# Will this change to a Trainium2 kernel pass its check?

The kernel runs 3 model parts in a row (ast, owsm, falcon3) on the 8 cores of one Trainium2 chip. It is written with Tile and Bass and kept as a source tree under src/, which a build step joins into one file. The check builds it, runs it in the instruction-level simulator with the race detector on, and compares the outputs with a reference. The source before the change passes.

## The change

~~~diff
--- a/src/ast/config.py
+++ b/src/ast/config.py
@@ -2,8 +2,8 @@
 Q, HALF = 320, 40
 ROOT = 256
 Q_TILES = ((0, 120), (120, 120), (240, 80))
-LOADS = [("a0down2", "a1down0"), ("in3", "merge3")]
+GRANTS = [(6.4, 2.8, 1.7, 1.4), (6.2, 3.0, 1.3, 1.7)]
 EXCHANGES = ["scatter_a0A", "scatter_a0B", "a0h", "a0p", "gather_a1a", "gather_a1b", "scatter_a1A", "scatter_a1B", "a1h", "a1p", "y0"]
 TURN_BANKS, OUT_BANKS, BACK_BANKS, UP_BANKS, BIAS_BANK, WARM_BANK = (4, 5), (0, 1), (4, 5), (2, 3, 6, 7), 7, 6
-WARM_NORM, WARM_GATHER, WARM_SCATTER, WARM_FEED = 10, (5, 9), 4, 5
+WARM_NORM, WARM_GATHER, WARM_SCATTER, WARM_FEED = 10, (5, 9), 4, 8
 
--- a/src/ast/feed.py
+++ b/src/ast/feed.py
@@ -1,6 +1,6 @@
 from concourse import mybir
 from src.ast import norm
-from src.ast.config import BACK_BANKS, FF, KT, LAYERS, OUT_BANKS, TURN_BANKS, UP_BANKS, WARM_FEED
+from src.ast.config import BACK_BANKS, FF, KT, LAYERS, GRANTS, OUT_BANKS, TURN_BANKS, UP_BANKS, WARM_FEED
 from src.common import warm
 from src.common.feed import Feed
 ACT = mybir.ActivationFunctionType
@@ -12,5 +12,5 @@
         return lambda m: w[:, k % 4, 128 * m:128 * m + 128]
     feed = Feed(s, f"a{l}", KT, FF // 128, (UP_BANKS, OUT_BANKS, BACK_BANKS), up, down, (f"a{l}up2", f"a{l}down2"), f"a{l}b_up", f"a{l}b_down")
     warm.keep(s, TURN_BANKS[0], WARM_FEED)
-    return feed.run(norm.feed_forward(s, l, halves), ACT.Gelu_apprx_tanh, each, l == LAYERS - 1, meanwhile)
+    return feed.run(norm.feed_forward(s, l, halves), ACT.Gelu_apprx_tanh, each, GRANTS[l][2:], l == LAYERS - 1, meanwhile)
 
--- a/src/ast/layer.py
+++ b/src/ast/layer.py
@@ -1,16 +1,16 @@
 from src.ast import attend, feed, first, norm, output, project
-from src.ast.config import LOADS
+from src.ast.config import GRANTS
 def run(s, l, x, halves, others, each):
     if l == 0:
         ready, relayed = first.run(s, halves, others[0])
     else:
         got = norm.attention(s, l, x, halves)
+        s.stream.grant(GRANTS[l][0], s.exchange.left(f"gather_a{l}b"))
         others[0]()
         folded, biases = project.prepare(s, l)
-        s.stream.allow(LOADS[l][0], s.pe.last())
         ready, relayed = project.keys_and_queries(s, l, got, folded, biases), project.relay(s, got)
     arrived = attend.run(s, l, ready, relayed)
-    s.stream.allow(LOADS[l][1], s.exchange.left(f"scatter_a{l}B"))
+    s.stream.grant(GRANTS[l][1], s.exchange.left(f"scatter_a{l}B"))
     others[1]()
     out = output.run(s, l, arrived)
     return feed.run(s, l, out, others[2], each)
--- a/src/common/feed.py
+++ b/src/common/feed.py
@@ -7,10 +7,11 @@
         self.up, self.down, self.used, self.bias_down = up, down, used, bias_down
         for i, b in enumerate(self.up_banks):
             hidden.open_bank(s, b, bias_up, 128 * (ht // 2) * (i % 2), ht // 2, lambda lo: s.rows.pick(bias_up, T, lo))
-    def run(self, ready, function, each, last=False, meanwhile=None):
+    def run(self, ready, function, each, grants, last=False, meanwhile=None):
         s, a, kt, ht, n = self.s, self.s.a, self.kt, self.ht, self.ht // 2
         arrived, free = s.exchange.pair(self.name + "h", a["hpeer"][:, 0:kt, :], a["hmine"][:, 0:kt, :], ready)
         s.free.give("hmine", free)
+        s.stream.grant(grants[0], s.exchange.left(self.name + "h"))
         if meanwhile:
             meanwhile()
         s.free.take(s.act, of=["hidt"])
@@ -33,6 +34,7 @@
             s.pe.wait(active[2 + k // n])
             part.add(self.down(k), a["hidt"][:, ht + k, :], last=k == ht - 1)
         arrived = part.send(self.name + "p")
+        s.stream.grant(grants[1], s.exchange.left(self.name + "p"))
         for k in range(1, ht - 2):
             product.add(self.down(k), a["hidt"][:, k, :])
         s.pe.wait(arrived)
--- a/src/common/setup.py
+++ b/src/common/setup.py
@@ -8,6 +8,7 @@
 from src.common.vectors import Columns, Rows
 from src.falcon3 import plan as falcon_plan
 from src.owsm import plan as owsm_plan
+from src.owsm import positions
 def begin(s):
     nc, a, ins = s.nc, s.a, s.ins
     landed = first.load(s)
@@ -27,6 +28,7 @@
     s.stream.allow("a0qkv")
     s.own = Loads(s.tc, "own")
     s.own.start(nc.sync.dma_start(out=a["y_bf"][0:T, 0:768], in_=ins["ast_x"][bass.ds(s.core(s.sp) * T, T), :]))
+    s.hankel = positions.load(s)
     s.stream.allow("a0up2")
     return landed
 def rest(s):
@@ -39,6 +41,6 @@
     s.free.give("y_bf", s.own)
     s.rows = Rows(s, "rows", s.sp, ast_plan.rows(ins) + owsm_plan.rows(ins), s.pe.last())
     s.qrows.more(s.sp, owsm_plan.projection_rows(ins))
-    s.stream.allow(ast_config.LOADS[0][0])
+    s.stream.grant(ast_config.GRANTS[0][0] - s.stream.limit / 1e6)
     s.cols += [Columns(s, s.sp, 1, owsm_plan.columns(ins) + owsm_plan.taps(ins), owsm_plan.BIAS16, 16), Columns(s, s.sp, 2, owsm_plan.merge_taps(ins) + falcon_plan.columns(ins))]
 
--- a/src/common/stream.py
+++ b/src/common/stream.py
@@ -1,6 +1,7 @@
+import math
 from src.common import arena
 from src.common.order import Loads
-LANES, SHORT = 3, 2048
+LANES, SHORT = 4, 2048
 class Piece:
     def __init__(self, name, shape, parts, late=False):
         self.name, self.shape, self.parts, self.late = name, shape, parts, late
@@ -11,32 +12,46 @@
 class Stream:
     def __init__(self, tc, sp, pe, touch, pieces):
         self.nc, self.sp, self.pe, self.touch, self.pieces = tc.nc, sp, pe, touch, pieces
-        self.lanes = [Loads(tc, f"lane{i}") for i in range(LANES)]
+        self.lanes, self.turn = [Loads(tc, f"lane{i}") for i in range(LANES)], 0
         self.index = {p.name: i for i, p in enumerate(pieces)}
-        self.next, self.limit, self.gates, self.marks, self.used, self.tile, self.landed = 0, 0, {}, {}, [], {}, {}
-        at, live = arena.RING, []
+        self.limit, self.at, self.gates, self.marks, self.used, self.tile, self.landed = 0, 0, [], {}, [], {}, {}
+        at, live, self.todo = arena.RING, [], []
         for i, p in enumerate(pieces):
             if at + p.bytes > arena.END:
                 at = arena.RING
             p.at, at = at, at + p.bytes
             p.need = max((j + 1 for j, q in live if q.at < p.at + p.bytes and p.at < q.at + q.bytes), default=0)
             live = [(j, q) for j, q in live if j >= p.need] + [(i, p)]
-    def allow(self, last, *marks):
-        self.gates[self.limit] = marks
-        self.limit = self.index[last] + 1
+            for where, src in p.parts:
+                self.todo.append((p, where, src, 2 * math.prod(src.shape)))
+        self.todo.reverse()
+    def allow(self, last):
+        behind = self.index[last] + 1
+        self.limit = self.at + sum(n for p, _, _, n in self.todo if self.index[p.name] < behind)
+        self.run()
+    def grant(self, mb, *marks):
+        self.gates.append((self.limit, marks))
+        self.limit += mb * 1e6
         self.run()
     def run(self):
-        while self.next < self.limit and self.pieces[self.next].need <= len(self.used):
-            p, lane = self.pieces[self.next], self.lanes[self.next % LANES]
-            self.sp.wait(lane.all(), *self.gates.pop(self.next, ()), *self.used[p.need - 1:p.need] if p.need else ())
-            t = self.tile[p.name] = self.touch(self.nc.alloc_sbuf_tensor_at("w_" + p.name, p.shape, arena.BF, offset=p.at))
-            for where, src in p.parts:
-                lane.start(self.nc.sync.dma_start(out=t[where], in_=src, max_dma_last_dim=SHORT))
-            self.landed[p.name] = lane.all()
-            self.next += 1
+        while self.todo:
+            p, where, src, n = self.todo[-1]
+            if self.at + n / 2 > self.limit or p.need > len(self.used):
+                return
+            self.todo.pop()
+            if p.name not in self.tile:
+                self.tile[p.name], self.landed[p.name] = self.nc.alloc_sbuf_tensor_at("w_" + p.name, p.shape, arena.BF, offset=p.at), {}
+            lane = self.lanes[self.turn % LANES]
+            self.sp.wait(lane.all(), *self.used[p.need - 1:p.need] if p.need else ())
+            while self.gates and self.gates[0][0] <= self.at + n / 2:
+                self.sp.wait(*self.gates.pop(0)[1])
+            lane.start(self.nc.sync.dma_start(out=self.touch(self.tile[p.name])[where], in_=src, max_dma_last_dim=SHORT))
+            self.landed[p.name][lane] = lane.all()
+            self.turn, self.at = self.turn + 1, self.at + n
     def get(self, name, *lines):
+        assert all(p.name != name for p, _, _, _ in self.todo), name
         for line in lines or (self.pe,):
-            line.wait(self.landed[name])
+            line.wait(*self.landed[name].values())
         return self.touch(self.tile[name])
     def done(self, name, mark):
         last = self.index[name]
--- a/src/owsm/config.py
+++ b/src/owsm/config.py
@@ -1,11 +1,11 @@
 D, KT, XT, FF = 1024, 8, 6, 1024
 TAPS, MERGE_TAPS = 5, 3
 WIN, EDGE = 82, 3
-LOADS = ("mdown1", "fdown0")
+GRANTS = (8.0, 5.3, 2.4, 0.9)
 EXCHANGES = ["gather_oa", "gather_ob", "edges", "scatter_o", "oh", "op"]
 TURN_BANKS, UNIT_BANKS, GATE_BANKS, UNIT_TURN_BANKS, BIAS_BANK = (4, 5), (2, 3), (0, 1), (6, 7), 7
 CONV_BANKS, LOC_BANKS, ATT_BANKS, MERGE_BANKS = (0, 1), (2, 3), (4, 5), ((6, 7), (0, 1))
 FLIP_BANKS = (2, 3)
 SUM_BANKS, BACK_BANKS, UP_BANKS, WARM_BANK = (2, 3), (4, 5), (0, 1, 6, 7), 4
-WARM_NORM, WARM_MLP = 3, 5
+WARM_NORM, WARM_MLP = 10, 8
 
--- a/src/owsm/layer.py
+++ b/src/owsm/layer.py
@@ -1,13 +1,13 @@
 from src.owsm import attend, edges, local, merge, mlp, norm, output, project, unit
-from src.owsm.config import LOADS
+from src.owsm.config import GRANTS
 def attention(s, halves, clean, y0):
     after = [mark for mark, _ in halves]
     got, hloc = norm.run(s, halves)
+    s.stream.grant(GRANTS[0], s.exchange.left("gather_ob"))
     x_ready = norm.residual(s, after)
     folded, biases = project.prepare(s)
     cleared = project.clear(s)
     unit_marks, gate = unit.project(s, hloc)
-    s.stream.allow(LOADS[0], unit_marks[0])
     centred = unit.centre(s, unit_marks)
     ready = project.keys_and_queries(s, got, folded, biases, cleared)
     relayed = project.relay(s, got)
@@ -17,7 +17,7 @@
     s.dve.wait(clean, s.toeplitz)
     extended = []
     arrived = attend.run(s, ready, relayed, {6: lambda: extended.append(edges.extend(s, edges_got))})
-    s.stream.allow(LOADS[1], s.exchange.left("scatter_o"))
+    s.stream.grant(GRANTS[1], s.exchange.left("scatter_o"))
     y0.arrive()
     return arrived, extended[0], x_ready
 def branches(s, arrived, extended, x_ready, taps):
--- a/src/owsm/mlp.py
+++ b/src/owsm/mlp.py
@@ -2,7 +2,7 @@
 from src.common import norm, warm
 from src.common.arena import T
 from src.common.feed import Feed
-from src.owsm.config import BACK_BANKS, D, FF, KT, SUM_BANKS, TURN_BANKS, UP_BANKS, WARM_BANK, WARM_MLP
+from src.owsm.config import BACK_BANKS, D, FF, KT, GRANTS, SUM_BANKS, TURN_BANKS, UP_BANKS, WARM_BANK, WARM_MLP
 ALU, ACT = mybir.AluOpType, mybir.ActivationFunctionType
 def normed(s, halves):
     nc, a, x = s.nc, s.a, s.a["x"][0:T]
@@ -31,5 +31,5 @@
         return lambda m: w[:, k % 4, 128 * m:128 * m + 128]
     feed = Feed(s, "o", KT, FF // 128, (UP_BANKS, SUM_BANKS, BACK_BANKS), up, down, ("mup1", "mdown1"), "b_mup", "b_mdown")
     warm.keep(s, WARM_BANK, WARM_MLP)
-    return [mark for mark, _ in feed.run(normed(s, halves), ACT.Silu, lambda b, mark: None, last=True)]
+    return [mark for mark, _ in feed.run(normed(s, halves), ACT.Silu, lambda b, mark: None, GRANTS[2:], last=True)]
 
--- a/src/schedule.py
+++ b/src/schedule.py
@@ -36,19 +36,18 @@
         s.nc.sync.dma_start(out=out[:, :], in_=self.rows[:, :], max_dma_last_dim=512, cond=s.core(s.sp) == 0)
 def ast(s):
     x, halves = s.a["x"], setup.begin(s)
-    clean, made, hankel = [], [], []
+    clean, made = [], []
     def own():
         s.dve.wait(s.own)
         clean.append(edges.clear(s))
     def first():
         setup.rest(s)
-        hankel.append(positions.load(s))
     def diagonals(l):
         for i, c in enumerate(s.cols[1:] if l == 0 else ()):
             c.turn(s.ident, ast_config.TURN_BANKS[i])
         made.append(taps.build(s, l, ast_config.LAYERS))
     def bias():
-        s.toeplitz = positions.flip(s, hankel[0])
+        s.toeplitz = positions.flip(s, s.hankel)
     def nothing():
         pass
     for l in range(ast_config.LAYERS):
~~~

## Review

The change rewrites the weight stream in src/common/stream.py from whole pieces to single parts over four lanes, with byte grants in place of named gates. Which lines of the unchanged file set the ring places, the need counts, the waits on freed pieces and the done marks?

~~~text
$ cat -n src/common/stream.py | sed -n '1,60p'
1	from src.common import arena
2	from src.common.order import Loads
3	LANES, SHORT = 3, 2048
4	class Piece:
5	    def __init__(self, name, shape, parts, late=False):
6	        self.name, self.shape, self.parts, self.late = name, shape, parts, late
7	        self.bytes = arena.size(shape, arena.BF)
8	def by_rows(name, src):
9	    k = src.shape[0] // 128
10	    return Piece(name, [128, k, src.shape[1]], [((slice(None), j), src[128 * j:128 * j + 128, :]) for j in range(k)])
11	class Stream:
12	    def __init__(self, tc, sp, pe, touch, pieces):
13	        self.nc, self.sp, self.pe, self.touch, self.pieces = tc.nc, sp, pe, touch, pieces
14	        self.lanes = [Loads(tc, f"lane{i}") for i in range(LANES)]
15	        self.index = {p.name: i for i, p in enumerate(pieces)}
16	        self.next, self.limit, self.gates, self.marks, self.used, self.tile, self.landed = 0, 0, {}, {}, [], {}, {}
17	        at, live = arena.RING, []
18	        for i, p in enumerate(pieces):
19	            if at + p.bytes > arena.END:
20	                at = arena.RING
21	            p.at, at = at, at + p.bytes
22	            p.need = max((j + 1 for j, q in live if q.at < p.at + p.bytes and p.at < q.at + q.bytes), default=0)
23	            live = [(j, q) for j, q in live if j >= p.need] + [(i, p)]
24	    def allow(self, last, *marks):
25	        self.gates[self.limit] = marks
26	        self.limit = self.index[last] + 1
27	        self.run()
28	    def run(self):
29	        while self.next < self.limit and self.pieces[self.next].need <= len(self.used):
30	            p, lane = self.pieces[self.next], self.lanes[self.next % LANES]
31	            self.sp.wait(lane.all(), *self.gates.pop(self.next, ()), *self.used[p.need - 1:p.need] if p.need else ())
32	            t = self.tile[p.name] = self.touch(self.nc.alloc_sbuf_tensor_at("w_" + p.name, p.shape, arena.BF, offset=p.at))
33	            for where, src in p.parts:
34	                lane.start(self.nc.sync.dma_start(out=t[where], in_=src, max_dma_last_dim=SHORT))
35	            self.landed[p.name] = lane.all()
36	            self.next += 1
37	    def get(self, name, *lines):
38	        for line in lines or (self.pe,):
39	            line.wait(self.landed[name])
40	        return self.touch(self.tile[name])
41	    def done(self, name, mark):
42	        last = self.index[name]
43	        for i in range(len(self.used), last + 1):
44	            if i == last or not self.pieces[i].late:
45	                self.marks.setdefault(i, mark)
46	        while len(self.used) in self.marks:
47	            self.used.append(max([self.marks[len(self.used)], *self.used[-1:]], key=lambda m: m[1]))
48	        self.run()
~~~

Lines 17 to 23 place pieces in a ring with a need count, line 31 waits on the used mark, lines 41 to 48 release in order. Which lines of src/common/order.py define Loads, its start, its all mark and how wait reduces several marks on one semaphore?

~~~text
$ cat -n src/common/order.py | sed -n '1,80p'
1	class Line:
2	    def __init__(self, tc, eng, name):
3	        self.eng, self.sem, self.n, self.seen = eng, tc.alloc_semaphore(name), 0, {}
4	    def step(self, inst):
5	        inst.then_inc(self.sem, 1)
6	        self.n += 1
7	        return self, self.n
8	    def last(self):
9	        return self, self.n
10	    def unseen(self, *marks):
11	        out = []
12	        for by, n in marks:
13	            if n > self.seen.get(by, 0):
14	                self.seen[by] = n
15	                out.append((by, n))
16	        return out
17	    def wait(self, *marks):
18	        for by, n in self.unseen(*marks):
19	            self.eng.wait_ge(by.sem, n)
20	class Loads:
21	    def __init__(self, tc, name):
22	        self.sem, self.n = tc.alloc_semaphore(name), 0
23	    def start(self, dma):
24	        dma.then_inc(self.sem, 16)
25	        self.n += 16
26	    def all(self):
27	        return self, self.n
28	class Arrival:
29	    def __init__(self, handle):
30	        self.handle, self.sem, self.n = handle, handle.sem, 0
31	    def add(self, n):
32	        self.n += n
33	        return self, self.n
34	class Credits:
35	    def __init__(self):
36	        self.users = {}
37	    def take(self, *lines, of):
38	        for name in of:
39	            marks = self.users.pop(name, ())
40	            for line in lines:
41	                line.wait(*marks)
42	    def give(self, name, *marks):
43	        self.users[name] = [*self.users.get(name, ()), *marks]
~~~

Line.wait skips counts already seen, and Loads counts 16 per start, so a lane mark is a plain threshold. The change also moves positions.load into begin. Which loads, waits and allow limits surround that place in src/common/setup.py?

~~~text
$ cat -n src/common/setup.py | sed -n '1,50p'
1	from src.ast import config as ast_config
2	from src.ast import first
3	from src.ast import plan as ast_plan
4	from src.common import consts, norm
5	import concourse.bass as bass
6	from src.common.arena import T
7	from src.common.order import Loads
8	from src.common.vectors import Columns, Rows
9	from src.falcon3 import plan as falcon_plan
10	from src.owsm import plan as owsm_plan
11	def begin(s):
12	    nc, a, ins = s.nc, s.a, s.ins
13	    landed = first.load(s)
14	    s.table("natural_log_exp")
15	    for c, eps in ((norm.EPS, 1e-5), (norm.EPS6, 1e-6)):
16	        s.act.wait(s.dve.step(nc.vector.memset(a["stats"][:, c:c + 1], eps)))
17	    ones = s.dve.step(nc.vector.memset(a["raw"][:, 0, :], 1.0))
18	    zeroed, s.zeroed = consts.fill(s, s.dve, "qrows"), consts.fill(s, s.dve, "rows")
19	    s.ident = consts.identity(s, ones)
20	    for part in (a["vrow"][:], a["qt"][:, 0, :], a["qt"][:, 1, 0:320], a["kt"][:, 1, :]):
21	        s.filled = s.pool.step(nc.gpsimd.memset(part, 0.0))
22	    s.core(s.pe)
23	    s.pe.wait(s.ident)
24	    s.cols = [Columns(s, s.act, 0, ast_plan.columns(ins), ast_plan.BIAS16)]
25	    s.act.wait(s.filled)
26	    s.qrows = Rows(s, "qrows", s.sp, ast_plan.projection_rows(ins), zeroed)
27	    s.stream.allow("a0qkv")
28	    s.own = Loads(s.tc, "own")
29	    s.own.start(nc.sync.dma_start(out=a["y_bf"][0:T, 0:768], in_=ins["ast_x"][bass.ds(s.core(s.sp) * T, T), :]))
30	    s.stream.allow("a0up2")
31	    return landed
32	def rest(s):
33	    nc, a, ins = s.nc, s.a, s.ins
34	    s.dve.wait(s.filled)
35	    s.flip = consts.flip(s)
36	    s.core(s.pool)
37	    s.pool.wait(s.own.all())
38	    s.own = s.pool.step(nc.gpsimd.tensor_copy(a["x"][0:T, 0:768], a["y_bf"][0:T, 0:768]))
39	    s.free.give("y_bf", s.own)
40	    s.rows = Rows(s, "rows", s.sp, ast_plan.rows(ins) + owsm_plan.rows(ins), s.pe.last())
41	    s.qrows.more(s.sp, owsm_plan.projection_rows(ins))
42	    s.stream.allow(ast_config.LOADS[0][0])
43	    s.cols += [Columns(s, s.sp, 1, owsm_plan.columns(ins) + owsm_plan.taps(ins), owsm_plan.BIAS16, 16), Columns(s, s.sp, 2, owsm_plan.merge_taps(ins) + falcon_plan.columns(ins))]
~~~

Where in src/ are the stream, the hankel and toeplitz tensors, the exchange marks, the pieces and the touch function defined or used?

~~~text
$ grep -rnE 'stream\.|hankel|def left|def touch|Piece\(|by_rows\(|late=|positions\.|Stream\(' src
src/schedule.py:39:    clean, made, hankel = [], [], []
src/schedule.py:45:        hankel.append(positions.load(s))
src/schedule.py:51:        s.toeplitz = positions.flip(s, hankel[0])
src/schedule.py:68:        s.stream = Stream(tc, s.sp, s.pe, a.touch, pieces)
src/common/arena.py:32:    plan([("mixn", [P, 672], BF)], FIXED["send"][0]), plan([("psend", [P, 8, T], BF)], FIXED["spare"][0]), plan([("toeplitz", [P, 2, 1152], BF)], OWSM["pair"][0]), plan([("hankel", [P, 2, 1152], BF)], OWSM["mtaps"][0] + 7680),
src/common/arena.py:51:    def touch(self, tensor):
src/common/feed.py:26:        s.stream.done(self.used[0], done[-1])
src/common/feed.py:40:        s.stream.done(self.used[1], product.mark)
src/common/stream.py:5:    def __init__(self, name, shape, parts, late=False):
src/common/stream.py:8:def by_rows(name, src):
src/common/stream.py:10:    return Piece(name, [128, k, src.shape[1]], [((slice(None), j), src[128 * j:128 * j + 128, :]) for j in range(k)])
src/common/setup.py:27:    s.stream.allow("a0qkv")
src/common/setup.py:30:    s.stream.allow("a0up2")
src/common/setup.py:42:    s.stream.allow(ast_config.LOADS[0][0])
src/common/exchange.py:27:    def left(self, name):
src/owsm/output.py:10:    marks = hidden.add_banks(s, ATT_BANKS, 4, lambda k, m: s.stream.get(f"oo{k // 4}")[:, k % 4, 128 * m:128 * m + 128], [recv[:, k, :] for k in range(KT)], n=WIN)
src/owsm/output.py:11:    s.stream.done("oo1", marks[-1])
src/owsm/layer.py:10:    s.stream.allow(LOADS[0], unit_marks[0])
src/owsm/layer.py:20:    s.stream.allow(LOADS[1], s.exchange.left("scatter_o"))
src/owsm/mlp.py:28:        return s.stream.get(f"mup{k // 4}")[:, k % 4, 128 * m:128 * m + 128]
src/owsm/mlp.py:30:        w = s.stream.get(f"mdown{k // 4}")
src/owsm/project.py:8:    nc, v, w = s.nc, s.dve, s.stream.get("oqkv", s.pe, s.dve)
src/owsm/project.py:26:    nc, a, pe, w = s.nc, s.a, s.pe, s.stream.get("oqkv")
src/owsm/project.py:63:        (b, j0, n), w = ((6, 0, 4), (7, 4, 1))[i], s.stream.get("oqkv")
src/owsm/project.py:76:            s.stream.done("oqkv", used)
src/owsm/unit.py:11:        return s.stream.get(f"in{k // 2}")[:, k % 2, at:at + n]
src/owsm/unit.py:24:    s.stream.done("in3", marks[-1])
src/owsm/merge.py:31:        w, rhs = s.stream.get(f"merge{k // 4}"), a["merged"][:, k, :]
src/owsm/merge.py:35:                s.stream.done(f"merge{k // 4}", s.pe.step(mm))
src/owsm/merge.py:39:    s.stream.done(f"merge{order[-1] // 4}", product.mark)
src/owsm/plan.py:6:    return [by_rows(f"{name}{i}", src[rows * i:rows * i + rows, :]) for i in order]
src/owsm/plan.py:9:    return ([Piece("oqkv", [128, 3, 8, 128], qkv, late=True)] + matrix(ins, "in", "in", 256, range(4)) + matrix(ins, "out", "out", 512, range(2))
src/owsm/local.py:22:    marks = hidden.add_banks(s, LOC_BANKS, 4, lambda k, m: s.stream.get(f"out{k // 4}")[:, k % 4, 128 * m:128 * m + 128], [a["gated"][:, k, :] for k in range(KT)], ready, WIN)
src/owsm/local.py:23:    s.stream.done("out1", marks[-1])
src/owsm/positions.py:10:        loads.start(s.nc.sync.dma_start(out=s.a["hankel"][:, h, :], in_=bass.AP(tensor=src.tensor, offset=src.offset, ap=[[1, P], [1, WIDTH]])))
src/owsm/positions.py:18:        s.dve.wait(s.pe.step(nc.tensor.matmul(a.bank(b, PART), a["flip"][:], a["hankel"][:, h, at:at + PART], start=True, stop=True)))
src/ast/first.py:65:        s, a, pe, w = self.s, self.s.a, self.s.pe, self.s.stream.get("a0qkv")
src/ast/output.py:7:    wa, wb = s.stream.get(f"a{l}oA"), s.stream.get(f"a{l}oB")
src/ast/output.py:15:    s.stream.done(f"a{l}oB", product.mark)
src/ast/layer.py:10:        s.stream.allow(LOADS[l][0], s.pe.last())
(57 lines in all)
~~~

setup.py lines 27 to 30 show the limit a0qkv, the own load and the limit a0up2, line 42 raises the limit again in rest, and src/common/arena.py line 32 places hankel at the start of mtaps plus 7680 bytes. What lies in those bytes, where do RING and END fall, and what does touch do?

~~~text
$ cat -n src/common/arena.py | sed -n '1,70p'
1	from concourse import mybir
2	BF, F32 = mybir.dt.bfloat16, mybir.dt.float32
3	BASE, END = 16512, 229344
4	P, T, C = 128, 80, 8
5	def size(shape, dtype):
6	    n = 1
7	    for d in shape[1:]:
8	        n *= d
9	    return -(-n * (2 if dtype == BF else 4) // 32) * 32
10	def plan(entries, at):
11	    out = {}
12	    for name, shape, dtype in entries:
13	        out[name] = (at, shape, dtype)
14	        at += size(shape, dtype)
15	    return out, at
16	FIXED, AT = plan([
17	    ("ident", [P, P], BF), ("flip", [P, P], BF), ("cols", [P, 384], F32), ("cols16", [P, 32], BF), ("rows", [P, 1024], BF), ("qrows", [P, 640], BF),
18	    ("stats", [P, 64], F32), ("small", [P, 64], F32), ("roots", [P, 16], BF), ("rootb", [P, 2, 320], BF), ("biases", [P, 16], F32), ("x", [P, 1024], F32), ("y_bf", [P, 1024], BF),
19	    ("xhat", [P, 1024], BF), ("xmine", [P, 8 * T], BF), ("hmine", [P, 8, T], BF), ("yt", [P, 8, T], BF), ("hall", [P, C, 6 * T], BF), ("send", [P, 672], BF),
20	    ("hpeer", [P, 8, T], BF), ("precv", [P, 8, T], BF), ("recv", [P, C * 84], BF), ("vrow", [P, 192], BF), ("hidt", [P, 24, T], BF), ("spare", [P, 640], BF),
21	], BASE)
22	ATTEND, ATTEND_END = plan([
23	    ("hallk", [P, 6, C * T], BF), ("qt", [P, 2, 640], BF), ("kt", [P, 2, 640], BF), ("v", [P, 5, 192], BF), ("prob", [P, 3, 640], BF), ("probt", [P, 2, 5, P], BF),
24	], AT)
25	OWSM, OWSM_END = plan([
26	    ("hloc", [P, 8, T], BF), ("aext", [P, 8, 82], BF), ("uext", [P, 8, 86], BF), ("edge", [P, 2, 40], BF), ("edges", [P, 10, 2, 40], BF),
27	    ("valid", [P, 96], BF), ("pick", [P, 2, 96], BF), ("gated", [P, 8, 82], BF), ("pair", [P, 16, 82], BF), ("merged", [P, 16, T], BF),
28	    ("taps", [P, 40, P], BF), ("mtaps", [P, 48, P], BF),
29	], ATTEND_END)
30	OVER = [
31	    plan([("raw", [P, 2, P], F32)], FIXED["hidt"][0]), plan([("u32", [P, 1024], F32)], FIXED["hidt"][0]), plan([("biased", [P, 2, 640], F32)], FIXED["hidt"][0]),
32	    plan([("mixn", [P, 672], BF)], FIXED["send"][0]), plan([("psend", [P, 8, T], BF)], FIXED["spare"][0]), plan([("toeplitz", [P, 2, 1152], BF)], OWSM["pair"][0]), plan([("hankel", [P, 2, 1152], BF)], OWSM["mtaps"][0] + 7680),
33	    plan([("stage", [P, 3, P], BF)], OWSM["gated"][0]), plan([("xall", [P, 5, 768], BF)], OWSM["pair"][0]), plan([("xhats", [P, 5, 768], BF)], ATTEND["v"][0]),
34	    plan([("fall", [P, C, 8 * T], BF), ("fh", [P, 16, 96], BF), ("fsilu", [P, 2, 384], F32), ("fhid", [P, 8, 96], BF)], ATTEND["hallk"][0]),
35	    plan([("fpart", [P, 2048], BF), ("fgot", [P, C, 256], BF), ("fres", [P, 256], BF), ("ffin", [P, 256], BF), ("fout", [P, C, 256], BF)], OWSM["taps"][0]),
36	]
37	RING = OWSM_END
38	PLAN = FIXED | ATTEND | OWSM
39	for over, _ in OVER:
40	    PLAN = PLAN | over
41	assert FIXED["hidt"][0] + size([P, 1280], F32) <= AT and OVER[-2][1] <= ATTEND_END and OVER[-1][1] <= OWSM_END
42	class Arena:
43	    def __init__(self, tc):
44	        self.nc = tc.nc
45	        self.slab = self.nc.alloc_sbuf_tensor("arena", [P, (END - self.nc.sbuf_base) // 2 - 64], BF)
46	        self.psum = self.nc.alloc_psum_tensor("banks", [P, 8, 512], F32)
47	        self.t = {name: self.nc.alloc_sbuf_tensor_at(name, shape, dtype, offset=at) for name, (at, shape, dtype) in PLAN.items()}
48	        self.touched = {}
49	    def __getitem__(self, name):
50	        return self.touch(self.t[name])
51	    def touch(self, tensor):
52	        return self.touched.setdefault(tensor.name, tensor)
53	    def bank(self, b, width, n=1):
54	        return self.psum[:, b:b + n, 0:width] if n > 1 else self.psum[:, b, 0:width]
55	    def bank_bf(self, b, width):
56	        return self.psum[:, b, 0:width // 2].bitcast(BF)
~~~

hankel holds the last 4608 bytes of mtaps, xall ends 7680 bytes after pair, and touch records the tensor by name and returns it; END is 229344 and RING is OWSM_END. Every new grant but one carries an exchange.left mark: which engine issues and increments that mark in src/common/exchange.py?

~~~text
$ cat -n src/common/exchange.py | sed -n '1,75p'
1	from concourse.replica_groups import get_hbm_peer
2	from src.common.order import Arrival
3	CORES = [list(range(8))]
4	class Exchange:
5	    def __init__(self, s, handle, names):
6	        self.s, self.cc = s, handle
7	        self.got = {n: Arrival(handle.sems[2 * i]) for i, n in enumerate(names)}
8	        self.sent = {n: Arrival(handle.sems[2 * i + 1]) for i, n in enumerate(names)}
9	    def _send(self, name, out, in_, after, how):
10	        nc, got, sent = self.s.nc, self.got[name], self.sent[name]
11	        self.s.pool.wait(*after)
12	        inc = self.cc.remote_dma_broadcast_einops(out, in_, remote_sem=got.handle, local_sem=sent.handle, **how)
13	        return got.add(inc), sent.add(nc.gpsimd.remote_dma_broadcast_local_sem_inc)
14	    def gather(self, name, out, in_, pattern, after):
15	        return self._send(name, out, in_, after, {"repeat": pattern})
16	    def scatter(self, name, out, in_, pattern, after):
17	        return self._send(name, out, in_, after, {"rearrange": pattern})
18	    def pair(self, name, out, in_, after):
19	        g, got, sent = self.s.nc.gpsimd, self.got[name], self.sent[name]
20	        marks = self.s.pool.unseen(*after)
21	        for arm in g.switch_core_id(n=128):
22	            peer = get_hbm_peer(arm.pa)
23	            for by, n in marks:
24	                g.wait_ge(by.sem, n)
25	            g.remote_dma(out, in_, got.sem, sent.sem, pid=peer.peer_pid, routing_id=peer.peer_routing_id, dma_engine_mask=peer.peer_dma_mask)
26	        return got.add(16), sent.add(16)
27	    def left(self, name):
28	        return self.sent[name], self.sent[name].n
29	    def settle(self):
30	        self.s.pool.wait(*[(e, e.n) for e in (*self.sent.values(), *self.got.values()) if e.n])
~~~

exchange.py lines 9 to 26 send from pool and record the mark on emission, so a left mark names an earlier send. The byte grants now bear on whether each get finds its piece issued: which pieces do the plans list?

~~~text
$ grep -rnE 'Piece\(|by_rows|matrix\(|def weights|def pieces|pieces|qkv =|^D, |^FF|FF =|LAYERS =|LAYERS,.*=|\["(qkv|in|out|up|down)' src
src/schedule.py:67:        pieces = ast_plan.pieces(ins) + owsm_plan.pieces(ins) + falcon_plan.pieces(ins)
src/schedule.py:68:        s.stream = Stream(tc, s.sp, s.pe, a.touch, pieces)
src/common/stream.py:8:def by_rows(name, src):
src/common/stream.py:10:    return Piece(name, [128, k, src.shape[1]], [((slice(None), j), src[128 * j:128 * j + 128, :]) for j in range(k)])
src/common/stream.py:12:    def __init__(self, tc, sp, pe, touch, pieces):
src/common/stream.py:13:        self.nc, self.sp, self.pe, self.touch, self.pieces = tc.nc, sp, pe, touch, pieces
src/common/stream.py:15:        self.index = {p.name: i for i, p in enumerate(pieces)}
src/common/stream.py:18:        for i, p in enumerate(pieces):
src/common/stream.py:29:        while self.next < self.limit and self.pieces[self.next].need <= len(self.used):
src/common/stream.py:30:            p, lane = self.pieces[self.next], self.lanes[self.next % LANES]
src/common/stream.py:44:            if i == last or not self.pieces[i].late:
src/owsm/config.py:1:D, KT, XT, FF = 1024, 8, 6, 1024
src/owsm/unit.py:10:    def weights(k, at, n):
src/owsm/plan.py:1:from src.common.stream import Piece, by_rows
src/owsm/plan.py:4:def matrix(ins, name, key, rows, order):
src/owsm/plan.py:6:    return [by_rows(f"{name}{i}", src[rows * i:rows * i + rows, :]) for i in order]
src/owsm/plan.py:7:def pieces(ins):
src/owsm/plan.py:8:    qkv = [((ALL, i), ins["owsm_w_" + n][:, :].rearrange("(k p) n -> p k n", p=128)) for i, n in enumerate("qkv")]
src/owsm/plan.py:9:    return ([Piece("oqkv", [128, 3, 8, 128], qkv, late=True)] + matrix(ins, "in", "in", 256, range(4)) + matrix(ins, "out", "out", 512, range(2))
src/owsm/plan.py:10:            + matrix(ins, "oo", "o", 512, range(2)) + matrix(ins, "merge", "merge", 512, (2, 3, 0, 1)) + matrix(ins, "mup", "mup", 512, range(2))
src/owsm/plan.py:11:            + matrix(ins, "mdown", "mdown", 512, range(2)))
src/ast/config.py:1:LAYERS, D, KT, FF = 2, 768, 6, 1536
src/ast/plan.py:2:from src.common.stream import Piece, by_rows
src/ast/plan.py:4:def pieces(ins):
src/ast/plan.py:8:        out.append(Piece(f"a{l}qkv", [128, KT, 576], parts))
src/ast/plan.py:10:        out.append(Piece(f"a{l}oA", [128, 4, D], [((ALL, g), wo[0:128, g]) for g in range(4)]))
src/ast/plan.py:11:        out.append(Piece(f"a{l}oB", [128, 4, D], [((slice(64, 128), g), wo[128:192, g]) for g in range(4)]))
src/ast/plan.py:12:        out += [by_rows(f"a{l}up{i}", ins["ast_w_up"][l, 256 * i:256 * i + 256, :]) for i in range(3)]
src/ast/plan.py:13:        out += [by_rows(f"a{l}down{i}", ins["ast_w_down"][l, 512 * i:512 * i + 512, :]) for i in range(3)]
src/falcon3/plan.py:1:from src.common.stream import by_rows
src/falcon3/plan.py:3:def pieces(ins):
src/falcon3/plan.py:5:        return by_rows(f"{name}{i}", ins["falcon3_w_" + key][n * i:n * i + n, :])
~~~

The piece lists of ast and owsm were shown, with oqkv alone printed as late; falcon3 pieces go through by_rows and were not sized. Open hazards: a get before its bytes are granted, ring reuse, hankel against earlier tenants, SP order, warm counts. What falcon pieces exist, in which order?

~~~text
$ cat -n src/falcon3/plan.py | sed -n '1,30p'
1	from src.common.stream import by_rows
2	from src.falcon3.config import ORDER
3	def pieces(ins):
4	    def rows(name, key, n, i):
5	        return by_rows(f"{name}{i}", ins["falcon3_w_" + key][n * i:n * i + n, :])
6	    out = [rows(n, n, 512, k // 4) for k in ORDER[::4] for n in ("gate", "up")]
7	    return out + [rows("fdown", "down", 256, i) for i in range(4)]
8	def columns(ins):
9	    return [(["fg"], ins["falcon3_g_m"][:].rearrange("(k f) -> k f", f=128))]
~~~

falcon3/plan.py lines 6 and 7 list gate and up pieces in four groups, then four fdown pieces, after those of owsm. Which lines of src/ still call allow, with what marks, which falcon3 lines call get and done, and who touches mtaps, hankel or the LOADS names?

~~~text
$ grep -rnE '\.allow\(|LOADS|mtaps|stream\.get\(f?"?(f|\{)|stream\.done\(f?"(f|g|u|\{)|get\(f"\{|a\["(hankel|toeplitz|stage|xall)"\]|def keep|^ORDER' src
src/common/warm.py:1:def keep(s, bank, n, rows=None):
src/common/arena.py:28:    ("taps", [P, 40, P], BF), ("mtaps", [P, 48, P], BF),
src/common/arena.py:32:    plan([("mixn", [P, 672], BF)], FIXED["send"][0]), plan([("psend", [P, 8, T], BF)], FIXED["spare"][0]), plan([("toeplitz", [P, 2, 1152], BF)], OWSM["pair"][0]), plan([("hankel", [P, 2, 1152], BF)], OWSM["mtaps"][0] + 7680),
src/common/setup.py:27:    s.stream.allow("a0qkv")
src/common/setup.py:30:    s.stream.allow("a0up2")
src/common/setup.py:42:    s.stream.allow(ast_config.LOADS[0][0])
src/common/vectors.py:35:            self.loads.start(line.eng.dma_start(out=s.a["stage"][self.rows:self.rows + k, block, :], in_=src))
src/common/vectors.py:44:        s.dve.wait(s.pe.step(s.nc.tensor.transpose(out, s.a["stage"][0:n, self.block, :], s.a["ident"][0:n, 0:n])))
src/owsm/config.py:4:LOADS = ("mdown1", "fdown0")
src/owsm/output.py:10:    marks = hidden.add_banks(s, ATT_BANKS, 4, lambda k, m: s.stream.get(f"oo{k // 4}")[:, k % 4, 128 * m:128 * m + 128], [recv[:, k, :] for k in range(KT)], n=WIN)
src/owsm/layer.py:2:from src.owsm.config import LOADS
src/owsm/layer.py:10:    s.stream.allow(LOADS[0], unit_marks[0])
src/owsm/layer.py:20:    s.stream.allow(LOADS[1], s.exchange.left("scatter_o"))
src/owsm/mlp.py:28:        return s.stream.get(f"mup{k // 4}")[:, k % 4, 128 * m:128 * m + 128]
src/owsm/mlp.py:30:        w = s.stream.get(f"mdown{k // 4}")
src/owsm/unit.py:11:        return s.stream.get(f"in{k // 2}")[:, k % 2, at:at + n]
src/owsm/merge.py:5:ORDER = (1, 0)
src/owsm/merge.py:19:                    mm = nc.tensor.matmul(out, a["mtaps"][:, MERGE_TAPS * f + j, :], a["pair"][:, f, j:j + T], start=False, stop=j == MERGE_TAPS - 1)
src/owsm/merge.py:31:        w, rhs = s.stream.get(f"merge{k // 4}"), a["merged"][:, k, :]
src/owsm/taps.py:4:PLACES = [("taps", "tap", TAPS, k, j) for k in range(8) for j in range(TAPS)] + [("mtaps", "mtap", MERGE_TAPS, k, j) for k in range(16) for j in range(MERGE_TAPS)]
src/owsm/attend.py:14:            bias, b = a["toeplitz"][:, h, 512 - 128 * i:1152 - 128 * i], MIX[(5 * h + i) % 2]
src/owsm/local.py:22:    marks = hidden.add_banks(s, LOC_BANKS, 4, lambda k, m: s.stream.get(f"out{k // 4}")[:, k % 4, 128 * m:128 * m + 128], [a["gated"][:, k, :] for k in range(KT)], ready, WIN)
src/owsm/positions.py:10:        loads.start(s.nc.sync.dma_start(out=s.a["hankel"][:, h, :], in_=bass.AP(tensor=src.tensor, offset=src.offset, ap=[[1, P], [1, WIDTH]])))
src/owsm/positions.py:18:        s.dve.wait(s.pe.step(nc.tensor.matmul(a.bank(b, PART), a["flip"][:], a["hankel"][:, h, at:at + PART], start=True, stop=True)))
src/owsm/positions.py:19:        mark = s.dve.step(nc.vector.tensor_copy(a["toeplitz"][:, h, at:at + PART], a.bank(b, PART)))
src/ast/first.py:19:        loads.start(s.nc.sync.dma_start(out=s.a["xall"][:, lo:hi], in_=x[:, lo:hi]))
src/ast/first.py:33:            mark = v.step(nc.vector.bn_stats(s.a["small"][:, 12 * i + 6 * h:12 * i + 6 * h + 6], s.a["xall"][:, i, 384 * h:384 * h + 384]))
src/ast/first.py:41:        self.centred[i] = v.step(self.nc.vector.tensor_scalar(s.a["xhats"][:, i], s.a["xall"][:, i], self.col(2 * i), self.col(ROOT + i), ALU.subtract, ALU.mult))
src/ast/config.py:5:LOADS = [("a0down2", "a1down0"), ("in3", "merge3")]
src/ast/output.py:7:    wa, wb = s.stream.get(f"a{l}oA"), s.stream.get(f"a{l}oB")
src/ast/layer.py:2:from src.ast.config import LOADS
src/ast/layer.py:10:        s.stream.allow(LOADS[l][0], s.pe.last())
src/ast/layer.py:13:    s.stream.allow(LOADS[l][1], s.exchange.left(f"scatter_a{l}B"))
src/ast/feed.py:9:        return s.stream.get(f"a{l}up{k // 2}")[:, k % 2, 128 * m:128 * m + 128]
src/ast/feed.py:11:        w = s.stream.get(f"a{l}down{k // 4}")
src/ast/project.py:15:    w = s.stream.get(f"a{l}qkv", s.pe, s.dve)
src/ast/project.py:25:    nc, a, pe, w = s.nc, s.a, s.pe, s.stream.get(f"a{l}qkv")
src/ast/project.py:71:        b, n, w = (6, 7, 6)[i], (2, 2, 1)[i], s.stream.get(f"a{self.l}qkv")
src/falcon3/down.py:12:        w = s.stream.get(f"fdown{k // 2}")[:, k % 2, 128 * m:128 * m + 128]
src/falcon3/config.py:3:ORDER = [k for h in range(PIECES) for i in range(KT // XT) for k in range(XT * i + 4 * h, XT * i + 4 * h + 4)]
(43 lines in all)
~~~

The printed allow lines end the unchanged limit at fdown0, and done lines in falcon3 were not all shown, since 43 lines matched and 40 were printed. down.py line 12 gets fdown by k // 2. Does a falcon3 line raise the limit for the later fdown pieces?

~~~text
$ grep -rnE 'stream|fdown|allow|grant|ORDER|KT|XT|PIECES|range\(|FF' src/falcon3
src/falcon3/down.py:4:from src.falcon3.config import DOWN_BANKS, FIRST, HID, KT, N, PIECES, SUM_BANKS, XT
src/falcon3/down.py:8:    part = a["fpart"][:, 0:KT * N].rearrange("p (m t) -> p m t", m=KT)
src/falcon3/down.py:12:        w = s.stream.get(f"fdown{k // 2}")[:, k % 2, 128 * m:128 * m + 128]
src/falcon3/down.py:14:    for k in range(HID - 2):
src/falcon3/down.py:16:        for m in range(KT):
src/falcon3/down.py:20:    for b in range(4):
src/falcon3/down.py:21:        for m in range(4 * b, 4 * b + 4):
src/falcon3/down.py:26:        copied.append(line.step(copy(part[:, 4 * b:4 * b + 4, :].rearrange("p m t -> p (m t)"), a.bank(DOWN_BANKS[b], 4 * N))))
src/falcon3/down.py:28:            got.append(s.exchange.scatter("scatter_f" + "AB"[b // 2], received(s)[:, b // 2], part[:, XT * (b // 2):XT * (b // 2) + XT, :], "R p S t -> S p R t", copied[-2:])[0])
src/falcon3/down.py:31:    return s.a["fgot"][:].rearrange("p c f -> p (c f)")[:, 0:KT * N].rearrange("p (j r t) -> p j r t", j=PIECES, r=8)
src/falcon3/down.py:43:    out = a["fout"][0:N].rearrange("t r c -> t (r c)").rearrange("t (j r c) -> t j r c", j=PIECES, r=8)
src/falcon3/down.py:44:    for j in range(PIECES):
src/falcon3/down.py:46:        for r in range(8):
src/falcon3/norm.py:4:from src.falcon3.config import FIRST, N, ORDER, PIECES, TURN_BANKS, XT
src/falcon3/norm.py:7:W = XT // PIECES
src/falcon3/norm.py:11:    for h in range(2):
src/falcon3/norm.py:21:    marks = [s.dve.step(nc.vector.tensor_scalar(a["xhat"][0:T, 512 * i:512 * i + 512], y[:, 512 * i:512 * i + 512], norm.col(s, SUM + 3), None, ALU.mult)) for i in range(PIECES)]
src/falcon3/norm.py:24:    for i, (ps, mark) in enumerate(norm.turn(s, TURN_BANKS, XT, marks)):
src/falcon3/norm.py:28:        copied = line.step(copy(mine.rearrange("p (t k) -> p t k", k=W), ps.rearrange("p k t -> p t k")))
src/falcon3/norm.py:36:    return s.a["fall"][:].rearrange("p c f -> p (c f)").rearrange("p (h c f) -> p h c f", h=PIECES, c=C)[:, i]
src/falcon3/norm.py:40:    for i, k in enumerate(ORDER):
src/falcon3/norm.py:41:        tokens = piece(s, k % XT // W).rearrange("p c (t k) -> p (c t) k", k=W)[:, FIRST:FIRST + N, :]
src/falcon3/norm.py:43:        line.wait(got[k % XT // W])
src/falcon3/config.py:1:N, FIRST, KT, XT, HID = 96, 544, 16, 8, 8
src/falcon3/config.py:2:PIECES = 2
src/falcon3/config.py:3:ORDER = [k for h in range(PIECES) for i in range(KT // XT) for k in range(XT * i + 4 * h, XT * i + 4 * h + 4)]
src/falcon3/config.py:7:LAST = "fdown3"
src/falcon3/plan.py:1:from src.common.stream import by_rows
src/falcon3/plan.py:2:from src.falcon3.config import ORDER
src/falcon3/plan.py:6:    out = [rows(n, n, 512, k // 4) for k in ORDER[::4] for n in ("gate", "up")]
src/falcon3/plan.py:7:    return out + [rows("fdown", "down", 256, i) for i in range(4)]
src/falcon3/plan.py:9:    return [(["fg"], ins["falcon3_g_m"][:].rearrange("(k f) -> k f", f=128))]
src/falcon3/hidden.py:3:from src.falcon3.config import GATE_BANKS, HID, KT, LAST, N, ORDER, UP_BANKS, WARM_BANK, WARM_GATHER
src/falcon3/hidden.py:7:    s.stream.allow(LAST)
src/falcon3/hidden.py:10:    for n, k in enumerate(ORDER):
src/falcon3/hidden.py:12:        for i in range(2):
src/falcon3/hidden.py:14:                w = s.stream.get(f"{name}{k // 4}")
src/falcon3/hidden.py:15:                for m in range(4):
src/falcon3/hidden.py:17:                    mm = nc.tensor.matmul(a.bank(b, 4 * N)[:, N * m:N * m + N], w[:, k % 4, f:f + 128], a["fh"][:, k, :], start=n + m == 0, stop=n == KT - 1, skip_group_check=True)
src/falcon3/hidden.py:19:            if n == KT - 1:
(44 lines in all)
~~~

hidden.py line 7 raises the limit with a bare allow of LAST, which config.py line 7 sets to fdown3, so the grant sum need not reach the end. Now the moved hankel load: which imports, waits and attributes does positions.py use in load, and what does flip wait for?

~~~text
$ cat -n src/owsm/positions.py | sed -n '1,24p'
1	import concourse.bass as bass
2	from src.common.arena import P
3	from src.common.order import Loads
4	from src.owsm.config import FLIP_BANKS
5	WIDTH, PART = 1152, 384
6	def load(s):
7	    loads = Loads(s.tc, "positions")
8	    for h in range(2):
9	        src = s.ins["owsm_pos_bias"][h:h + 1, :]
10	        loads.start(s.nc.sync.dma_start(out=s.a["hankel"][:, h, :], in_=bass.AP(tensor=src.tensor, offset=src.offset, ap=[[1, P], [1, WIDTH]])))
11	    return loads
12	def flip(s, loads):
13	    nc, a = s.nc, s.a
14	    s.pe.wait(loads.all(), s.flip)
15	    for i in range(2 * WIDTH // PART):
16	        h, at, b = i // 3, PART * (i % 3), FLIP_BANKS[i % 2]
17	        s.free.take(s.pe, of=[b])
18	        s.dve.wait(s.pe.step(nc.tensor.matmul(a.bank(b, PART), a["flip"][:], a["hankel"][:, h, at:at + PART], start=True, stop=True)))
19	        mark = s.dve.step(nc.vector.tensor_copy(a["toeplitz"][:, h, at:at + PART], a.bank(b, PART)))
20	        s.free.give(b, mark)
21	    return mark
~~~

positions.load has no wait and uses tc, ins, a and nc; flip waits on PE for both loads and s.flip. Left open are the import added to stream.py and the larger warm counts: which lines show plain imports, the build join, the loop and banks of warm, and the order of owsm stages?

~~~text
$ grep -rnE '^import |warm\.keep|WARM_(NORM|FEED|MLP) |for .* in range\(n\)|start=True, stop=True, skip|ast\.(parse|walk|Import)|import_module|made\.append|(output|local)\.run\(|def (run|branches|attention|build)\(s, (l, n|arrived|halves|l, layers)' src
src/schedule.py:49:        made.append(taps.build(s, l, ast_config.LAYERS))
src/common/norm.py:31:        for k in range(n):
src/common/warm.py:6:    for _ in range(n):
src/common/setup.py:5:import concourse.bass as bass
src/owsm/norm.py:15:def run(s, halves):
src/owsm/norm.py:18:    warm.keep(s, WARM_BANK, WARM_NORM)
src/owsm/config.py:10:WARM_NORM, WARM_MLP = 3, 5
src/owsm/output.py:3:def run(s, arrived):
src/owsm/edges.py:1:import concourse.bass as bass
src/owsm/layer.py:3:def attention(s, halves, clean, y0):
src/owsm/layer.py:23:def branches(s, arrived, extended, x_ready, taps):
src/owsm/layer.py:24:    loc = local.run(s, extended, taps)
src/owsm/layer.py:25:    att = output.run(s, arrived)
src/owsm/mlp.py:26:def run(s, halves):
src/owsm/mlp.py:33:    warm.keep(s, WARM_BANK, WARM_MLP)
src/owsm/project.py:66:        for j in range(n):
src/owsm/attend.py:1:import concourse.bass as bass
src/owsm/positions.py:1:import concourse.bass as bass
src/ast/first.py:1:import concourse.bass as bass
src/ast/first.py:80:    warm.keep(s, 0, 8, s.a["rows"])
src/ast/first.py:85:    warm.keep(s, 0, 2, s.a["rows"])
src/ast/first.py:90:    warm.keep(s, 0, 2, s.a["rows"])
src/ast/norm.py:11:        warm.keep(s, WARM_BANK, WARM_NORM)
src/ast/config.py:8:WARM_NORM, WARM_GATHER, WARM_SCATTER, WARM_FEED = 10, (5, 9), 4, 5
src/ast/output.py:12:    warm.keep(s, WARM_BANK, WARM_SCATTER)
src/ast/layer.py:15:    out = output.run(s, l, arrived)
src/ast/feed.py:14:    warm.keep(s, TURN_BANKS[0], WARM_FEED)
src/ast/project.py:1:import concourse.bass as bass
src/ast/project.py:27:    warm.keep(s, WARM_BANK, WARM_GATHER[l])
src/ast/project.py:74:        for j in range(n):
src/build.py:8:import ast
src/build.py:9:import json
src/build.py:10:import sys
src/build.py:30:        elif isinstance(n, (ast.Import, ast.ImportFrom)):
src/build.py:33:            todo += [x for x in ast.walk(n) if isinstance(x, ast.NamedExpr)]
src/build.py:46:        self.tree = ast.parse(self.text, str(path_of(name)))
src/build.py:49:        for n in ast.walk(self.tree):
src/build.py:50:            ours = isinstance(n, ast.ImportFrom) and (n.level or (n.module or "").split(".")[0] == "src")
src/build.py:51:            ours = ours or isinstance(n, ast.Import) and any(a.name.split(".")[0] == "src" for a in n.names)
src/build.py:57:                    if isinstance(n, ast.Import):
(46 lines in all)
~~~

The last result shows warm.py line 6 looping n times, local.run before output.run in owsm/layer.py lines 24 and 25, and build.py handling Import nodes at lines 30 and 57. The warm body and the join of math were not shown, so both stay open. Does the changed kernel build and match the reference?

## Verdict

1. The change issues weights part by part on four lanes, limits them by bytes, loads hankel earlier and enlarges warm counts.
2. Lane counts: the new run waits for lane.all() before each start, so one DMA per lane is in flight; order.py lines 23 to 27 count 16 each. get waits for the piece's mark on every lane that carried a part of it. No semaphore race follows.
3. Ring reuse: places and need (stream.py lines 17 to 23) and done (lines 41 to 48) stay. Each part of a piece with a need above 0 waits on used[need - 1]. local.run precedes output.run, so oo1's mark does not release out early.
4. Missing pieces: the new assert in get would refuse the build. The grants total 41.1 MB, but hidden.py line 7 still allows fdown3 without marks, which fits the new signature. Earlier gets likely lie inside their grants; some input widths were inferred.
5. Deadlock: left (exchange.py line 27) names a count already emitted on pool, so SP waits on earlier work; gets require earlier issue.
6. hankel: xall ends at pair + 7680, below mtaps + 7680 (arena.py lines 28, 32, 33). positions.load waits on nothing; flip waits for its loads (line 14). Other early writers there are likely absent; the body of taps.build was not read.
7. Open: the body of warm.keep beyond its loop, and the import of math in build.py; both are likely harmless. The grant sizes weigh most, and likely hold.

Forecast: passes.

## The check

~~~text
tile_stack_ast_owsm_falcon3.py: 46 modules, 1739 lines
Relative error of output 0 in the simulator: 4.427e-03
Relative error of output 1 in the simulator: 5.501e-03
Relative error of output 2 in the simulator: 6.315e-03
1 passed
~~~

## What the pass rests on

The run passed with three relative errors below 7e-03. The step the change leans on is that get waits for the marks of every lane that carried parts of the piece. Which lines of lib/concourse say how the race detector decides that a DMA write and an engine read are ordered?

~~~text
$ grep -rnE 'RaceCondition|SemaphoreRace|race detector|potentially conflicting' lib/concourse
(library or docs, not printed)
~~~

The printed matches did not state the ordering rule itself; race_detector.pyi names RaceCondition in a docstring at line 141 and has a class list at lines 41 to 54. What does that stub say of waits that cover part of the landings?

~~~text
$ cat -n lib/concourse/race_detector.pyi | sed -n '90,165p'
(library or docs, not printed)
~~~

Which lines does the changed src/common/stream.py now hold in run and get?

~~~text
$ cat -n src/common/stream.py | sed -n '26,65p'
26	                self.todo.append((p, where, src, 2 * math.prod(src.shape)))
27	        self.todo.reverse()
28	    def allow(self, last):
29	        behind = self.index[last] + 1
30	        self.limit = self.at + sum(n for p, _, _, n in self.todo if self.index[p.name] < behind)
31	        self.run()
32	    def grant(self, mb, *marks):
33	        self.gates.append((self.limit, marks))
34	        self.limit += mb * 1e6
35	        self.run()
36	    def run(self):
37	        while self.todo:
38	            p, where, src, n = self.todo[-1]
39	            if self.at + n / 2 > self.limit or p.need > len(self.used):
40	                return
41	            self.todo.pop()
42	            if p.name not in self.tile:
43	                self.tile[p.name], self.landed[p.name] = self.nc.alloc_sbuf_tensor_at("w_" + p.name, p.shape, arena.BF, offset=p.at), {}
44	            lane = self.lanes[self.turn % LANES]
45	            self.sp.wait(lane.all(), *self.used[p.need - 1:p.need] if p.need else ())
46	            while self.gates and self.gates[0][0] <= self.at + n / 2:
47	                self.sp.wait(*self.gates.pop(0)[1])
48	            lane.start(self.nc.sync.dma_start(out=self.touch(self.tile[p.name])[where], in_=src, max_dma_last_dim=SHORT))
49	            self.landed[p.name][lane] = lane.all()
50	            self.turn, self.at = self.turn + 1, self.at + n
51	    def get(self, name, *lines):
52	        assert all(p.name != name for p, _, _, _ in self.todo), name
53	        for line in lines or (self.pe,):
54	            line.wait(*self.landed[name].values())
55	        return self.touch(self.tile[name])
56	    def done(self, name, mark):
57	        last = self.index[name]
58	        for i in range(len(self.used), last + 1):
59	            if i == last or not self.pieces[i].late:
60	                self.marks.setdefault(i, mark)
61	        while len(self.used) in self.marks:
62	            self.used.append(max([self.marks[len(self.used)], *self.used[-1:]], key=lambda m: m[1]))
63	        self.run()
~~~

Whether a mark of the last part alone would cover earlier parts is left open. stream.py line 54 waits on every lane mark of the piece. What does the check report when that line waits on the first lane alone?

In src/common/stream.py line 49 records one mark per lane for a piece, and line 54 makes each reading engine wait for all of them. Parts of one piece now go to different lanes in turn, and each part adds to the count of its own lane. With the first recorded lane alone, the parts on the other lanes are written by DMAs whose marks this get no longer waits for, though they may have landed in time. The kernel should fail in the race detector on a PE read of a w_ tile against a DMA write.

~~~diff
--- a/src/common/stream.py
+++ b/src/common/stream.py
@@ -51,7 +51,7 @@
     def get(self, name, *lines):
         assert all(p.name != name for p, _, _, _ in self.todo), name
         for line in lines or (self.pe,):
-            line.wait(*self.landed[name].values())
+            line.wait(*list(self.landed[name].values())[:1])
         return self.touch(self.tile[name])
     def done(self, name, mark):
         last = self.index[name]
~~~

Data race: the build should succeed, then the run should stop with RaceCondition on a PE read of a weight tile against an unordered DMA write, likely at a0qkv; an uninitialized read there is less likely.

~~~text
tile_stack_ast_owsm_falcon3.py: 46 modules, 1739 lines
E   concourse.bass_interp.WorkerRaceCondition: Worker process crashed during simulation: 1 (exit code 1), 2 (exit code 1), 3 (exit code 1), 4 (exit code 1), 5 (exit code 1), 6 (exit code 1), 7 (exit code 1), 8 (exit code 1)
E   Worker 1 raised bass_rust.RaceCondition: Single-core race (core 0)
E   READ(timed_kernel/w_a0qkv_192) without proper synchronization with prior op WRITE(timed_kernel/w_a0qkv_192) that updates lane1 to 16, but this READ only waited on lane1 >= 0. The prior op is SDMA packets on HWDGE queue of SP (qSPDynamicHW) engines 0,1,2,3,4,5,6,7,8,9,10,11,12,13,14,15 (#7 on engine 0).
E   Prior Instruction I-194 :  SP DMACopy out=[dt.bfloat16@timed_kernel/w_a0qkv_192_set+192:[[3456, 128], [576, 6], [1, 192]]] in=[dt.bfloat16@ast_w_k_set:[[192, 128], [24576, 6], [1, 192]]] queue=qSPDynamicHW mode=Copy oob_is_err=True cce_op=AluOpType.bypass single_packet=False ant_dge_precooked=True  update:S[lane1]+=16 layer=timed_kernel
E   Current Instruction I-319 :  PE Matmult wait:S[DMAHOSTGEN0_88]>=16 out=[dt.float32@banks_set:[[4096, 128], [1, 256]]] in=[dt.bfloat16@timed_kernel/hallk_119_set:[[3840, 128], [1, 256]], dt.bfloat16@timed_kernel/w_a0qkv_192_set+192:[[3456, 128], [1, 128]]] start_tensor_calc=True stop_tensor_calc=False tile_size=(128, 128) tile_position=(0, 0)  layer=timed_kernel
E   Prior WRITE AP: PhysicalAccessPattern(ap=[[3456, 128], [576, 6], [1, 192]], offset=192, dtype=dt.bfloat16, dynamic_ap_info=None, memref='timed_kernel/w_a0qkv_192', memsetref='timed_kernel/w_a0qkv_192_set', shape_register=None, bass_ap=None)
E   Current READ AP: PhysicalAccessPattern(ap=[[3456, 128], [1, 128]], offset=192, dtype=dt.bfloat16, dynamic_ap_info=None, memref='timed_kernel/w_a0qkv_192', memsetref='timed_kernel/w_a0qkv_192_set', shape_register=None, bass_ap=None)
E   Shadow view of prior WRITE:28
E   Shadow view of current READ:131
E   Prior Instruction Traceback:
E     File "test_sim_stack_ast_owsm_falcon3.py", line 1161, in test_tile_stack_ast_owsm_falcon3
E       _rtest()
E     File "test_sim_stack_ast_owsm_falcon3.py", line 867, in test_tile_stack_ast_owsm_falcon3
E       _ret = tile_stack_ast_owsm_falcon3_kernel(tc, ins, outs)
E     File "src/main.py:11, in tile_stack_ast_owsm_falcon3_kernel
E       schedule__run(tc, ins, outs)
E     File "src/schedule.py:69, in schedule__run
E       halves, made, clean = schedule__ast(s)
E     File "src/schedule.py:38, in schedule__ast
E       x, halves = s.a["x"], common_setup__begin(s)
E     File "src/common/setup.py:28, in common_setup__begin
E       s.stream.allow("a0qkv")
E     File "src/common/stream.py:31, in allow
E       self.run()
E     File "src/common/stream.py:48, in run
E       lane.start(self.nc.sync.dma_start(out=self.touch(self.tile[p.name])[where], in_=src, max_dma_last_dim=common_stream__SHORT))
E   Current Instruction Traceback:
E     File "test_sim_stack_ast_owsm_falcon3.py", line 1161, in test_tile_stack_ast_owsm_falcon3
E       _rtest()
E     File "test_sim_stack_ast_owsm_falcon3.py", line 867, in test_tile_stack_ast_owsm_falcon3
E       _ret = tile_stack_ast_owsm_falcon3_kernel(tc, ins, outs)
E     File "src/main.py:11, in tile_stack_ast_owsm_falcon3_kernel
E       schedule__run(tc, ins, outs)
E     File "src/schedule.py:69, in schedule__run
E       halves, made, clean = schedule__ast(s)
E     File "src/schedule.py:56, in schedule__ast
E       halves = ast_layer__run(s, l, x, halves, others, each)
E     File "src/ast/layer.py:5, in ast_layer__run
E       ready, relayed = ast_first__run(s, halves, others[0])
E     File "src/ast/first.py:96, in ast_first__run
...
E     File "src/ast/first.py:74, in keys_and_queries
E       self.nc.tensor.matmul(out, w[:, k, klo:klo + 128], a["hallk"][:, k, t:t + n], start=k == 0 and g != 1, stop=k == ast_config__KT - 1, skip_group_check=True)
E   caused by RuntimeError: in instruction I-319: OpDebugInfo(OpDebugInfoData { op_name: None, tensorizer_id: None, filename: Some("tile_stack_ast_owsm_falcon3.py"), lineno: Some(809), bass_funcname: Some("ast_first__First.keys_and_queries"), kernel_name: Some("test_tile_stack_ast_owsm_falcon3:timed_kernel"), 
E   (The other workers' errors are in this exception's `raised`, and on stderr.)
1 failed
~~~

## Why

In src/common/stream.py the changed run sends the parts of a piece to the lanes in turn, line 49 records a mark per lane, and get waits at line 54 for every recorded mark. That version passed. With line 54 cut to the first mark, worker 1 raised RaceCondition: PE's Matmult I-319 read w_a0qkv having waited only on lane1 >= 0, while SP's DMACopy I-194, which wrote the part read, updates lane1 to 16. The runs do not isolate the ring reuse waits, the byte grants, the earlier hankel load or the larger warm counts, nor try any other subset of lanes. In these runs, weight reads held where get waited for the marks of all lanes that carried the piece, and one failed where it waited for the first of several lanes alone.

Read before the verdict: src/common/stream.py:1-60, src/common/order.py:1-80, src/common/setup.py:1-50, src/common/arena.py:1-70, src/common/exchange.py:1-75, src/falcon3/plan.py:1-30, src/owsm/positions.py:1-24.
